# Will this change to a Trainium2 kernel pass its check?

The kernel runs 3 model parts in a row (internlm, longf, tinymoe) on the 8 cores of one Trainium2 chip. It is written with Tile and Bass and kept as a source tree under src/, which a build step joins into one file. The check builds it, runs it in the instruction-level simulator with the race detector on, and compares the outputs with a reference. The source before the change passes.

## The change

~~~diff
--- a/src/common/arena.py
+++ b/src/common/arena.py
@@ -18,7 +18,7 @@
     4: "q/k transposed of tiles 0..2, weights of a unit transposed; x1 transposed; norms; up, even",
     5: "scores, even units; internlm output, block 1; longf k of tile 0; longf up; gate, odd; added slices",
     6: "scores, odd units; longf q/v of tile 0; y0 turned back; longf down; up, odd",
-    7: "mix of a unit; gates of the expert layer; y0 of tile 0 turned back; longf down; rows of the expert layer (5 and 6 too); expert sum",
+    7: "mix of a unit; gates of the expert layer ahead of longf's units; y0 of tile 0 turned back; longf down; rows of the expert layer (5 and 6 too); expert sum",
 }
 class Places:
     def __init__(self, tensors):
--- a/src/longf/attend.py
+++ b/src/longf/attend.py
@@ -31,7 +31,8 @@
     return k.bank[7 - 4 * (u % 2)][0:64, 0:128]
 def mix_pe(k, u):
     t, h, n = where(u)
-    softmax.mix_pe(k, u, mix_bank(k, u), [k.t.vv[:, j, 64 * h : 64 * h + 64] for j in range(n // 128)], [(k.s.me, max(u - 1, FIRST_UNIT))])
+    free = [(k.s.gp, 3)] if u == FIRST_UNIT else [(k.s.me, max(u - 1, FIRST_UNIT))]
+    softmax.mix_pe(k, u, mix_bank(k, u), [k.t.vv[:, j, 64 * h : 64 * h + 64] for j in range(n // 128)], free)
 def mixed_dve(k, u):
     t, h, n = where(u)
     softmax.mixed(k, u, mix_bank(k, u), k.t.lmix[:, h, 128 * t : 128 * t + 128], k.nc.vector)
--- a/src/order/attention.py
+++ b/src/order/attention.py
@@ -3,15 +3,16 @@
 from src.longf import handover
 from src.longf import plan as lplan
 from src.longf import project as lproject
+from src.tinymoe import gates
 from src.tinymoe import plan as mplan
 def sp(k):
     plan.load(k)
     plan.load_output(k)
     lplan.load_heads(k)
+    mplan.load_small(k)
     plan.load_rest(k)
     mplan.load_pieces(k, 0, 1)
     lplan.load_small(k)
-    mplan.load_small(k)
     k.here = k.nc.sync.partition_id() == 0
 def pe(k):
     warm.ones_pe(k, 8, 6)
@@ -138,6 +139,7 @@
     attend.weigh_dve(k, 9)
     attend.mixed_dve(k, 8)
     attend.mixed_dve(k, 9)
+    gates.diagonal_dve(k)
     for b in range(3):
         output.block_dve(k, b)
 def pool(k):
--- a/src/order/longf.py
+++ b/src/order/longf.py
@@ -2,6 +2,7 @@
 from src.internlm import gather
 from src.internlm import output as first
 from src.longf import attend, handover, plan, project, scatter
+from src.tinymoe import gates
 from src.tinymoe import plan as mplan
 def sp(k):
     handover.out_sp(k)
@@ -12,6 +13,7 @@
 def pe(k):
     first.begin_pe(k, 1)
     first.early_pe(k)
+    gates.pe(k)
     for n in range(2):
         project.pe(k, n)
     warm.pe(k, 2, 7)
@@ -43,6 +45,7 @@
     for step, u in zip("xxtxttxxtxtt", (10, 11, 10, 12, 11, 12, 13, 14, 13, 15, 14, 15)):
         (attend.exp_act if step == "x" else attend.turned_act)(k, u)
 def dve(k):
+    gates.dve(k)
     for n in range(2):
         project.dve(k, n)
     steps = {"m": attend.max_dve, "w": attend.weigh_dve, "o": attend.mixed_dve}
--- a/src/order/mlp.py
+++ b/src/order/mlp.py
@@ -2,7 +2,7 @@
 from src.internlm import deliver
 from src.internlm import output as first
 from src.longf import finish, mlp, output, parts, plan, scatter
-from src.tinymoe import enter, gates
+from src.tinymoe import enter
 from src.tinymoe import plan as mplan
 def sp(k):
     scatter.out_sp(k)
@@ -20,7 +20,6 @@
     enter.sent_sp(k, (0, 1))
 def pe(k):
     first.late_pe(k)
-    gates.pe(k)
     output.begin_pe(k)
     first.begin_pe(k, 2)
     first.block_pe(k, 2, 7)
@@ -63,9 +62,7 @@
         enter.squares_act(k)
         enter.rms_act(k)
 def dve(k):
-    gates.diagonal_dve(k)
     first.dve(k, 1)
-    gates.dve(k)
     output.dve(k)
     mlp.turned_dve(k)
     first.dve(k, 2)
--- a/src/tinymoe/gates.py
+++ b/src/tinymoe/gates.py
@@ -1,11 +1,10 @@
 from src.common.types import ALU
-from src.longf.config import FIRST_UNIT, UNITS
+from src.internlm.config import UNITS
 from src.tinymoe.config import EXPERTS, TOKENS
 def diagonal_dve(k):
     dve, t, gp = k.nc.vector, k.t, k.s.gp
     k.stream.wait(dve, "gates")
     dve.wait_ge(k.s.idl, 16)
-    dve.wait_ge(k.s.xl, 1)
     dve.tensor_copy(t.gtf, t.gt).then_inc(gp, 1)
     dve.wait_ge(gp, 1)
     for e in range(EXPERTS):
@@ -14,7 +13,7 @@
 def pe(k):
     pe, t, s = k.nc.tensor, k.t, k.s
     pe.wait_ge(s.gp, 2)
-    pe.wait_ge(s.me, FIRST_UNIT + UNITS)
+    pe.wait_ge(s.me, UNITS)
     pe.matmul(k.bank[7][:, 0 : EXPERTS * TOKENS], t.ones[0:TOKENS, :], t.diag.rearrange("t e u -> t (e u)"), start=True, stop=True).then_inc(s.gq, 1)
 def dve(k):
     dve, t, s = k.nc.vector, k.t, k.s
--- a/src/tinymoe/plan.py
+++ b/src/tinymoe/plan.py
@@ -8,7 +8,7 @@
     "sg": (R2 + 19072, (128, 2, 4, 96), F32), "hid3": (R2 + 12928, (128, 2, 4, 96), BF),
     "got": (R4, (128, 8, 96), BF), "goth": (R4 + 1536, (64, 8, 96), BF), "gm": (R4 + 6400, (128, 12), BF), "gt": (R4 + 6432, (96, 5), BF),
     "gtf": (R4 + 6464, (96, 5), F32), "gb": (R4 + 6496, (128, 5, 96), F32), "xn": (R4 + 8416, (128, 384), BF), "hown": (R4 + 9184, (64, 12, 32), BF), "hx": (R1 + 14464, (64, 3, 12, 32), BF),
-    "tb": (R4 + 9952, (96, 192), BF), "onesf": (LAST, (64, 64), F32), "pickr": (LAST + 256, (64, 32), F32), "picked": (LAST + 384, (64, 12, 32), BF), "diag": (R2 + 3712, (96, 5, 96), BF),
+    "tb": (R4 + 9952, (96, 192), BF), "onesf": (LAST, (64, 64), F32), "pickr": (LAST + 256, (64, 32), F32), "picked": (LAST + 384, (64, 12, 32), BF), "diag": (R2 + 19072, (96, 5, 96), BF),
     **{f"piece{j}": (SLOTS[j % len(SLOTS)], (128, 4, 1536) if kind == "down" else (128, 12, 512), BF) for j, (kind, _) in enumerate(PIECES)},
 }
 LOCAL = "gp gq rq xs hp hw hr hs mg mu sl sb hd dw yy pd pa sm su".split()
~~~

## Review

The diff moves gates.pe and gates.dve ahead of longf's units and diag to R2 + 19072. It also drops the wait on xl and lowers the wait of gates.pe on me from FIRST_UNIT + UNITS to internlm's UNITS. This look reads src/tinymoe/gates.py, named in the diff: which tiles, semaphores and counts do diagonal_dve, pe and dve use?

~~~text
$ cat -n src/tinymoe/gates.py | sed -n '1,40p'
1	from src.common.types import ALU
2	from src.longf.config import FIRST_UNIT, UNITS
3	from src.tinymoe.config import EXPERTS, TOKENS
4	def diagonal_dve(k):
5	    dve, t, gp = k.nc.vector, k.t, k.s.gp
6	    k.stream.wait(dve, "gates")
7	    dve.wait_ge(k.s.idl, 16)
8	    dve.wait_ge(k.s.xl, 1)
9	    dve.tensor_copy(t.gtf, t.gt).then_inc(gp, 1)
10	    dve.wait_ge(gp, 1)
11	    for e in range(EXPERTS):
12	        last = dve.tensor_scalar(t.diag[:, e], t.ident[0:TOKENS, 0:TOKENS], t.gtf[:, e : e + 1], None, ALU.mult)
13	    last.then_inc(gp, 1)
14	def pe(k):
15	    pe, t, s = k.nc.tensor, k.t, k.s
16	    pe.wait_ge(s.gp, 2)
17	    pe.wait_ge(s.me, FIRST_UNIT + UNITS)
18	    pe.matmul(k.bank[7][:, 0 : EXPERTS * TOKENS], t.ones[0:TOKENS, :], t.diag.rearrange("t e u -> t (e u)"), start=True, stop=True).then_inc(s.gq, 1)
19	def dve(k):
20	    dve, t, s = k.nc.vector, k.t, k.s
21	    dve.wait_ge(s.gq, 1)
22	    dve.tensor_copy(t.gb.rearrange("p e t -> p (e t)"), k.bank[7][:, 0 : EXPERTS * TOKENS]).then_inc(s.gp, 1)
~~~

gates.py showed gp reaching 3 at line 22, gq guarding that copy, and xl at line 8 ahead of writing gtf and diag; bank 7 readers elsewhere were not shown. The next question, from the R2 and R4 placements in the diff: which tiles lie in R2, R4 and LAST, with which offsets and shapes?

~~~text
$ grep -rnE '\bR[0-9]\b|\bLAST\b' src
src/tinymoe/plan.py:1:from src.common.arena import LAST, R1, R2, R4, SLOTS
src/tinymoe/plan.py:7:    "h": (R1 + 41600, (128, 3, 12, 32), BF), "y2": (R2 + 28288, (96, 1536), BF), "part": (R2 + 3712, (128, 12, 96), BF),
src/tinymoe/plan.py:8:    "sg": (R2 + 19072, (128, 2, 4, 96), F32), "hid3": (R2 + 12928, (128, 2, 4, 96), BF),
src/tinymoe/plan.py:9:    "got": (R4, (128, 8, 96), BF), "goth": (R4 + 1536, (64, 8, 96), BF), "gm": (R4 + 6400, (128, 12), BF), "gt": (R4 + 6432, (96, 5), BF),
src/tinymoe/plan.py:10:    "gtf": (R4 + 6464, (96, 5), F32), "gb": (R4 + 6496, (128, 5, 96), F32), "xn": (R4 + 8416, (128, 384), BF), "hown": (R4 + 9184, (64, 12, 32), BF), "hx": (R1 + 14464, (64, 3, 12, 32), BF),
src/tinymoe/plan.py:11:    "tb": (R4 + 9952, (96, 192), BF), "onesf": (LAST, (64, 64), F32), "pickr": (LAST + 256, (64, 32), F32), "picked": (LAST + 384, (64, 12, 32), BF), "diag": (R2 + 3712, (96, 5, 96), BF),
src/schedule.py:8:    ("last", experts.LAST, None, {"y1": "y1d"}, ("y0 rest", "y1", "y2")),
src/internlm/output.py:4:LAST = (6, 7)
src/internlm/output.py:35:        for b in (3, 4) if rank(arm) not in LAST else ():
src/internlm/output.py:39:        for b, lo in ((6, 12), (3, 0), (4, 0)) if rank(arm) in LAST else ((6, 12),):
src/internlm/plan.py:1:from src.common.arena import A, B, R1, R4
src/internlm/plan.py:6:    "gain": (R1, (128, 16), BF), "cs": (R1 + 32, (128, 2, 5, 64), BF), "ssq": (R1 + 1312, (128, 8), F32), "rms": (R1 + 1344, (128, 8), F32),
src/internlm/plan.py:7:    "lnv": (R1 + 1376, (128, 8), F32), "stat": (R1 + 1408, (128, 16, 4), F32), "rot": (R1 + 1664, (128, 2, 4, 3, 64), F32),
src/internlm/plan.py:8:    "qk": (R1 + 7808, (128, 2, 3, 128), BF), "qkT": (R1 + 9344, (128, 3, 640), BF), "v": (R1 + 13184, (128, 5, 128), BF), "hT": (R1 + 14464, (128, 2, 16, 128), BF),
src/internlm/plan.py:9:    "p": (R1 + 22656, (128, 2, 640), BF), "pn": (R1 + 25216, (128, 2, 640), BF), "pT": (R1 + 27776, (128, 2, 640), BF),
src/internlm/plan.py:10:    "mine": (R1 + 30336, (128, 5, 256), BF), "xo": (R1 + 32896, (128, 1024), BF), "xo0": (R1 + 34944, (32, 1024), BF),
src/internlm/plan.py:11:    "yT": (R1 + 36992, (128, 8, 128), BF), "yT0": (R1 + 39040, (128, 8, 32), BF), "yn": (R1 + 39552, (128, 1024), BF), "yn0": (R1 + 30336, (32, 1024), BF),
src/internlm/plan.py:12:    "junk": (R4, (128, 2048), BF),
src/common/arena.py:3:R1 = CONST + 3136
src/common/arena.py:4:R2 = R1 + 43904
src/common/arena.py:5:R4 = R2 + 41504
src/common/arena.py:6:A = R4 + 10336
src/common/arena.py:10:LAST = C + 3 * PIECE
src/common/arena.py:11:assert LAST + 1152 <= 229344
src/common/arena.py:12:SLOTS = [A, A + PIECE, A + 2 * PIECE, R1 + 1664, *(zone + n * PIECE for zone in (B, C) for n in range(3))]
src/order/experts.py:37:ARRIVAL, LAST = (deliver.arrived_sp,), (deliver.rest_sp, finish.arrived_sp)
src/longf/plan.py:1:from src.common.arena import C, R2
src/longf/plan.py:6:    "q": (R2, (128, 2, 256), BF), "kk": (R2 + 1024, (128, 2, 384), BF), "vv": (R2 + 2560, (128, 3, 192), BF),
src/longf/plan.py:7:    "lx": (R2 + 3712, (128, 2, 2, 3, 128), BF), "lown": (R2 + 8320, (128, 2, 3, 64), BF), "lmix": (R2 + 9088, (64, 3, 256), BF),
src/longf/plan.py:8:    "mixo": (R2 + 10624, (128, 6, 64), BF), "tmp": (R2 + 11392, (128, 384), F32), "x1": (R2 + 12928, (128, 384), F32),
src/longf/plan.py:9:    "x1b": (R2 + 14464, (128, 384), BF), "x1T": (R2 + 15232, (128, 3, 2, 64), BF), "xg": (R2 + 16000, (128, 4, 3, 2, 64), BF), "hid": (R2 + 19072, (128, 6, 256), BF),
src/longf/plan.py:10:    "part2": (R2 + 22144, (128, 2, 768), BF), "w3": (R2 + 22144, (128, 6, 128), BF), "got2": (R2 + 28288, (128, 4, 384), BF), "x1l": (R2 + 31360, (128, 384), BF),
src/longf/plan.py:11:    "y1b": (R2 + 34432, (128, 384), BF), "rows": (R2 + 35200, (128, 1536), BF), "vec": (R2 + 38272, (128, 4, 384), BF),
src/longf/plan.py:12:    "bn": (R2 + 41408, (128, 6), F32), "mv": (R2 + 41440, (128, 2), F32),
src/longf/plan.py:13:    "ln": (R2 + 41472, (128, 8), F32),
~~~

The placements answered: diag at the new R2 + 19072 shares its start with hid and sg, and the old R2 + 3712 shares it with lx and part; gt and gb lie in R4, where junk starts at R4. From the diff's hunk on src/tinymoe/plan.py: what does load_small load, and under which waits?

~~~text
$ cat -n src/tinymoe/plan.py | sed -n '1,60p'
1	from src.common.arena import LAST, R1, R2, R4, SLOTS
2	from src.common.stream import SHORT
3	from src.common.types import BF, F32
4	from src.internlm.config import TILES
5	from src.tinymoe.config import CHUNKS, PIECES
6	PLACES = {
7	    "h": (R1 + 41600, (128, 3, 12, 32), BF), "y2": (R2 + 28288, (96, 1536), BF), "part": (R2 + 3712, (128, 12, 96), BF),
8	    "sg": (R2 + 19072, (128, 2, 4, 96), F32), "hid3": (R2 + 12928, (128, 2, 4, 96), BF),
9	    "got": (R4, (128, 8, 96), BF), "goth": (R4 + 1536, (64, 8, 96), BF), "gm": (R4 + 6400, (128, 12), BF), "gt": (R4 + 6432, (96, 5), BF),
10	    "gtf": (R4 + 6464, (96, 5), F32), "gb": (R4 + 6496, (128, 5, 96), F32), "xn": (R4 + 8416, (128, 384), BF), "hown": (R4 + 9184, (64, 12, 32), BF), "hx": (R1 + 14464, (64, 3, 12, 32), BF),
11	    "tb": (R4 + 9952, (96, 192), BF), "onesf": (LAST, (64, 64), F32), "pickr": (LAST + 256, (64, 32), F32), "picked": (LAST + 384, (64, 12, 32), BF), "diag": (R2 + 3712, (96, 5, 96), BF),
12	    **{f"piece{j}": (SLOTS[j % len(SLOTS)], (128, 4, 1536) if kind == "down" else (128, 12, 512), BF) for j, (kind, _) in enumerate(PIECES)},
13	}
14	LOCAL = "gp gq rq xs hp hw hr hs mg mu sl sb hd dw yy pd pa sm su".split()
15	REMOTE = [*(f"x5r{r}" for r in range(3)), "x6r0", "x6r1", "x7r"]
16	SENT = ["x5s", "x6s", "x7s"]
17	EARLY = 8
18	def room(k, j):
19	    s = k.s
20	    if j == 0:
21	        return [(s.tx, 6), (s.sq, 9)]
22	    if j < 3:
23	        return [(s.tx, 2 * TILES), (s.sq, 3 * TILES), (s.acc, TILES)]
24	    if j == 3:
25	        return [(s.pv, 10)]
26	    if j < 7:
27	        return [(s.oo, 2)]
28	    if j < 10:
29	        return [(s.lo, 1), (s.up, 3), (s.dn, 2)][: j - 6]
30	    return [(s.mg, 1), (s.mu, 1), (s.mg, 2), (s.mu, 2), (s.dw, 1)][j - 10 : j - 9]
31	def load_small(k):
32	    k.stream.load("gates", (k.t.gt, k.ins["tinymoe_gates"][:]))
33	    k.stream.load("gm", (k.t.gm, k.ins["tinymoe_g_m"].rearrange("(p c) -> p c", c=CHUNKS)))
34	def parts_of(k, j):
35	    kind, e = PIECES[j]
36	    dst, src = getattr(k.t, f"piece{j}"), k.ins["tinymoe_w_" + kind][e]
37	    if kind == "down":
38	        src, step = src.rearrange("(f p) n -> p f n", p=128), 1
39	    else:
40	        src, step = src.rearrange("(p c) n -> p c n", c=CHUNKS), 2 if j < EARLY else 4
41	    return [(dst[:, c : c + step], src[:, c : c + step]) for c in range(0, dst.shape[1], step)]
42	def load_parts(k, j, lo, hi):
43	    name, parts = f"piece{j}", parts_of(k, j)
44	    if lo == 0:
45	        for sem, value in room(k, j):
46	            k.nc.sync.wait_ge(sem, value)
47	        k.stream.book(name, len(parts))
48	    for n, part in list(zip(k.stream.numbers[name], parts))[lo:hi]:
49	        k.stream.start(n, *part, 2 * SHORT if 0 < j < 3 else SHORT if j < EARLY else None)
50	def load_pieces(k, lo, hi):
51	    for j in range(lo, hi):
52	        load_parts(k, j, 0, CHUNKS)
~~~

load_small loads gt and gm through k.stream.load with no wait of its own, while load_parts, when lo is 0, waits on the counts that room lists and books numbers. The load now stands earlier, and the diff's gates wait depends on it. This look reads src/common/stream.py, imported at line 2: how are numbers, slots and semaphore counts bound to load order?

~~~text
$ cat -n src/common/stream.py | sed -n '1,70p'
1	RING, SHORT = 16, 1024
2	class Stream:
3	    def __init__(self, nc, tc):
4	        self.nc, self.ring = nc, [tc.alloc_semaphore(f"ring{n}") for n in range(RING)]
5	        self.numbers, self.next = {}, 0
6	    def book(self, name, count):
7	        assert name not in self.numbers, name
8	        self.numbers[name] = range(self.next, self.next + count)
9	        self.next += count
10	        return self.numbers[name]
11	    def start(self, n, dst, src, cut=None):
12	        if n >= RING:
13	            self.nc.sync.wait_ge(self.ring[n % RING], 16 * (n // RING))
14	        self.nc.sync.dma_start(dst, src, max_dma_last_dim=cut).then_inc(self.ring[n % RING], 16)
15	    def load(self, name, *parts, cut=None):
16	        for n, (dst, src) in zip(self.book(name, len(parts)), parts):
17	            self.start(n, dst, src, cut)
18	    def wait(self, engine, *names):
19	        for name in names:
20	            for part in range(len(self.numbers[name])):
21	                self.wait_part(engine, name, part)
22	    def wait_part(self, engine, name, part):
23	        n = self.numbers[name][part]
24	        engine.wait_ge(self.ring[n % RING], 16 * (n // RING + 1))
~~~

stream.py answered: a number starts after the one 16 earlier has landed (lines 12-14), and waits go by name (lines 18-24), so a new load order moves numbers consistently once booked. From the diff's hunk on src/order/attention.py: where does the DVE stand around diagonal_dve?

~~~text
$ cat -n src/order/attention.py | sed -n '92,152p'
92	    attend.exp_act(k, 7)
93	    attend.turned_act(k, 6)
94	    attend.exp_act(k, 8)
95	    attend.turned_act(k, 7)
96	    attend.exp_act(k, 9)
97	    attend.turned_act(k, 8)
98	    attend.turned_act(k, 9)
99	def dve(k):
100	    for i in range(2):
101	        for b in range(2):
102	            turn.dve(k, i, b)
103	    project.products_dve(k, 0)
104	    turn.dve(k, 2, 0)
105	    turn.dve(k, 2, 1)
106	    for i in range(2, 5):
107	        u = 2 * (i - 2)
108	        project.products_dve(k, i - 1)
109	        if u:
110	            attend.mixed_dve(k, u - 1)
111	        attend.max_dve(k, u)
112	        attend.max_dve(k, u + 1)
113	        if i == 2:
114	            turn.dve(k, i + 1, 0)
115	        attend.weigh_dve(k, u)
116	        if i == 3:
117	            turn.dve(k, i + 1, 0)
118	        if i == 2:
119	            turn.dve(k, i + 1, 1)
120	        attend.weigh_dve(k, u + 1)
121	        if i == 3:
122	            turn.dve(k, i + 1, 1)
123	        if i < 4:
124	            attend.mixed_dve(k, u)
125	    project.products_dve(k, 4)
126	    project.sums(k, 4, 1, k.nc.vector)
127	    attend.mixed_dve(k, 4)
128	    attend.max_dve(k, 6)
129	    attend.max_dve(k, 7)
130	    attend.mixed_dve(k, 5)
131	    attend.weigh_dve(k, 6)
132	    attend.max_dve(k, 8)
133	    attend.weigh_dve(k, 7)
134	    attend.max_dve(k, 9)
135	    attend.mixed_dve(k, 6)
136	    attend.weigh_dve(k, 8)
137	    attend.mixed_dve(k, 7)
138	    attend.weigh_dve(k, 9)
139	    attend.mixed_dve(k, 8)
140	    attend.mixed_dve(k, 9)
141	    for b in range(3):
142	        output.block_dve(k, b)
143	def pool(k):
144	    consts.pool(k)
145	    for half in range(2):
146	        project.sums(k, 0, half, k.nc.gpsimd)
147	    for half in range(2):
148	        project.sums(k, 1, half, k.nc.gpsimd)
149	    for half in range(2):
150	        project.sums(k, 2, half, k.nc.gpsimd)
151	    gather.pool(k, 1)
152	    for half in range(2):
~~~

On the DVE, diagonal_dve would come after mixed_dve 9 (line 140) and before block_dve (line 142); the sp part was not in these lines. From the diff's hunk on src/order/longf.py, whose context has warm.pe(k, 2, 7) after the new gates.pe: what do PE and DVE run between gates.pe and the first mix_pe?

~~~text
$ cat -n src/order/longf.py | sed -n '1,62p'
1	from src.common import warm
2	from src.internlm import gather
3	from src.internlm import output as first
4	from src.longf import attend, handover, plan, project, scatter
5	from src.tinymoe import plan as mplan
6	def sp(k):
7	    handover.out_sp(k)
8	    mplan.load_pieces(k, 1, 2)
9	    plan.load_output(k)
10	    mplan.load_pieces(k, 2, 3)
11	    plan.load_up(k)
12	def pe(k):
13	    first.begin_pe(k, 1)
14	    first.early_pe(k)
15	    for n in range(2):
16	        project.pe(k, n)
17	    warm.pe(k, 2, 7)
18	    for u in (10, 11, 12):
19	        attend.scores_pe(k, u)
20	    attend.turn_pe(k, 10)
21	    first.block_pe(k, 1, 5, 0, 6)
22	    attend.turn_pe(k, 11)
23	    attend.mix_pe(k, 10)
24	    first.block_pe(k, 1, 5, 6, 12)
25	    attend.turn_pe(k, 12)
26	    attend.mix_pe(k, 11)
27	    first.block_pe(k, 1, 5, 12, 16)
28	    attend.mix_pe(k, 12)
29	    for u in (13, 14, 15):
30	        attend.scores_pe(k, u)
31	    first.block_pe(k, 1, 6, 0, 4)
32	    attend.turn_pe(k, 13)
33	    first.block_pe(k, 1, 6, 4, 8)
34	    attend.turn_pe(k, 14)
35	    attend.mix_pe(k, 13)
36	    first.block_pe(k, 1, 6, 8, 12)
37	    attend.turn_pe(k, 15)
38	    attend.mix_pe(k, 14)
39	    attend.mix_pe(k, 15)
40	def act(k):
41	    for n in range(2):
42	        project.act(k, n)
43	    for step, u in zip("xxtxttxxtxtt", (10, 11, 10, 12, 11, 12, 13, 14, 13, 15, 14, 15)):
44	        (attend.exp_act if step == "x" else attend.turned_act)(k, u)
45	def dve(k):
46	    for n in range(2):
47	        project.dve(k, n)
48	    steps = {"m": attend.max_dve, "w": attend.weigh_dve, "o": attend.mixed_dve}
49	    for step, u in zip("mmwmwowoommwmwowoo", (10, 11, 10, 12, 11, 10, 12, 11, 12, 13, 14, 13, 15, 14, 13, 15, 14, 15)):
50	        steps[step](k, u)
51	def pool(k):
52	    handover.sent_pool(k)
53	    handover.halo_pool(k)
54	    gather.first_pool(k)
55	    scatter.pool(k)
56	PROGRAMS = (sp, pool, pe, act, dve)
~~~

Between the new gates.pe and mix_pe 10 the PE runs project.pe 0 and 1, warm.pe(k, 2, 7), scores of units 10 to 12, turns of units 10 and 11 and part of an output block, and gates.dve heads this DVE program. Hazards: warm overwriting bank 7 before gates.dve copies it, diag against hid, the idl and gates waits, and gp. From warm.pe: is 7 a bank there, what is written, under which wait?

~~~text
$ cat -n src/common/warm.py | sed -n '1,30p'
1	def ones_pe(k, count, bank):
2	    k.nc.tensor.wait_ge(k.s.con, 1)
3	    rows = k.t.ones.unsqueeze(1).to_broadcast([128, 4, 128])
4	    for _ in range(count):
5	        k.nc.tensor.matmul(k.bank[bank], k.t.ones, rows, start=True, stop=True)
6	def pe(k, count, bank):
7	    rows = k.t.ident.unsqueeze(1).to_broadcast([128, 4, 128])
8	    for _ in range(count):
9	        k.nc.tensor.matmul(k.bank[bank], k.t.ident, rows, start=True, stop=True)
~~~

Lines 6-9 answer it: warm.pe fills the named bank, here 7, with matmuls and no wait, so only project.pe could order it behind the bank 7 copy of gates.dve. From the calls at order/longf.py lines 15-17 and 46-47: does project.pe 0 or 1 wait on something the DVE raises in project.dve, after gates.dve?

~~~text
$ cat -n src/longf/project.py | sed -n '1,60p'
1	from src.common.matmul import accumulate
2	from src.common.types import ACT, ALU
3	from src.longf.config import B_3, B_K, B_Q, B_V, CHUNKS, SCALE, X_IN
4	ORDER = (1, 0)
5	KBANK, QBANK = (2, 5), (3, 6)
6	def join_pool(k):
7	    g, t = k.nc.gpsimd, k.t
8	    k.stream.wait(g, "heads")
9	    for n, w in enumerate((t.wq2, t.wk2)):
10	        g.tensor_copy(t.w3[:, :, 64 * n : 64 * n + 64], w[:, :, 128:192]).then_inc(k.s.wj, 1)
11	def pe(k, n):
12	    pe, t, s, l = k.nc.tensor, k.t, k.s, ORDER[n]
13	    if n == 0:
14	        k.stream.wait(pe, "heads", "biases")
15	        pe.wait_ge(s.ex, 10)
16	        pe.wait_ge(s.yb0, 3)
17	        pe.wait_ge(s.wj, 2)
18	    ones, row = t.ones[64:65, :], lambda at, lo, hi: t.rows[64:65, at + lo : at + hi]
19	    kacc, qacc = k.bank[KBANK[n]], k.bank[QBANK[n]]
20	    biases = [(kacc[:, 0:128], row(B_K, 0, 128), ones), (kacc[:, 128:256], row(B_3, 0, 128), ones), (qacc[:, 0:128], row(B_Q, 0, 128), ones), (qacc[:, 128:320], ones, row(B_V, 0, 192))]
21	    for j, (out, left, right) in enumerate(biases):
22	        pe.matmul(out, left, right, start=j % 2 == 0, stop=False, skip_group_check=True)
23	    x = [t.lx[:, l, c // 3, c % 3] for c in range(CHUNKS)]
24	    order = [c + h for c in range(3) for h in (0, 3)]
25	    for n, c in enumerate(order):
26	        if n % 2 == 0:
27	            pe.wait_ge(getattr(s, f"x2r{l}{c}"), X_IN)
28	        ends = n == CHUNKS - 1
29	        pe.matmul(kacc[:, 0:128], t.wk2[:, c, 0:128], x[c], start=False, stop=ends, skip_group_check=True)
30	        last = pe.matmul(kacc[:, 128:256], t.w3[:, c], x[c], start=False, stop=ends, skip_group_check=True)
31	    last.then_inc(s.lk, 1)
32	    accumulate(pe, qacc[:, 0:128], ((t.wq2[:, c, 0:128], x[c]) for c in order), new=False)
33	    accumulate(pe, qacc[:, 128:320], ((x[c], t.wv2[:, c]) for c in order), new=False).then_inc(s.lq, 1)
34	def dve(k, n):
35	    dve, t, l, acc = k.nc.vector, k.t, ORDER[n], k.bank[KBANK[n]]
36	    here = slice(128 * l, 128 * l + 128)
37	    dve.wait_ge(k.s.lk, n + 1)
38	    dve.tensor_copy(t.kk[:, 0, here], acc[:, 0:128])
39	    dve.tensor_copy(t.kk[0:64, 1, here], acc[64:128, 128:256])
40	    dve.tensor_scalar(t.q[0:64, 1, here], acc[0:64, 128:256], SCALE, None, ALU.mult).then_inc(k.s.ld, 1)
41	def act(k, n):
42	    a, t, l, acc = k.nc.scalar, k.t, ORDER[n], k.bank[QBANK[n]]
43	    a.wait_ge(k.s.lq, n + 1)
44	    a.activation(t.q[:, 0, 128 * l : 128 * l + 128], acc[:, 0:128], ACT.Copy, scale=SCALE)
45	    a.copy(t.vv[:, l], acc[:, 128:320]).then_inc(k.s.la, 1)
~~~

project.pe waits on the loads, ex, yb0, wj and x2r counts (lines 14-17, 27), while project.dve raises ld, which project.pe does not wait on. From those names and from gp, gq, me and idl of gates.py: who raises each, and does any increment come after gates.dve or reach gp's counts from elsewhere?

~~~text
$ grep -rnE '\b(yb0|wj|gp|gq|me|ex|idl)\b.*|"x2r|x2r\{' src
src/tinymoe/gates.py:5:    dve, t, gp = k.nc.vector, k.t, k.s.gp
src/tinymoe/gates.py:7:    dve.wait_ge(k.s.idl, 16)
src/tinymoe/gates.py:9:    dve.tensor_copy(t.gtf, t.gt).then_inc(gp, 1)
src/tinymoe/gates.py:10:    dve.wait_ge(gp, 1)
src/tinymoe/gates.py:13:    last.then_inc(gp, 1)
src/tinymoe/gates.py:16:    pe.wait_ge(s.gp, 2)
src/tinymoe/gates.py:17:    pe.wait_ge(s.me, FIRST_UNIT + UNITS)
src/tinymoe/gates.py:18:    pe.matmul(k.bank[7][:, 0 : EXPERTS * TOKENS], t.ones[0:TOKENS, :], t.diag.rearrange("t e u -> t (e u)"), start=True, stop=True).then_inc(s.gq, 1)
src/tinymoe/gates.py:21:    dve.wait_ge(s.gq, 1)
src/tinymoe/gates.py:22:    dve.tensor_copy(t.gb.rearrange("p e t -> p (e t)"), k.bank[7][:, 0 : EXPERTS * TOKENS]).then_inc(s.gp, 1)
src/tinymoe/reduce.py:15:            me, moves = rank(arm), {}
src/tinymoe/reduce.py:16:            for odd in (me % 2, 1 - me % 2):
src/tinymoe/reduce.py:18:                moves[2 * group + odd] = [(t.got[:, me], t.part[:, whole], 0), (t.goth[:, me], t.part[lo : lo + 64, 3 * group + 1], 0)]
src/tinymoe/reduce.py:19:            send_all(g, arm, moves, getattr(s, f"x6r{me // 4}"), s.x6s, NEAR)
src/tinymoe/reduce.py:37:        me = rank(arm)
src/tinymoe/reduce.py:38:        whole, half = SLICE * me + 64 * (me % 2), SLICE * me + 128 * (1 - me % 2)
src/tinymoe/reduce.py:39:        if me:
src/tinymoe/plan.py:14:LOCAL = "gp gq rq xs hp hw hr hs mg mu sl sb hd dw yy pd pa sm su".split()
src/internlm/turn.py:6:        pe.wait_ge(k.s.idl, 16)
src/internlm/output.py:16:        pe.wait_ge(s.ex, UNITS)
src/internlm/output.py:55:    dve.tensor_copy(k.t.yT[:, b], one(k, 0, b)).then_inc(s.yb0, 1)
src/internlm/plan.py:16:LOCAL = "idl con sq tx xe acc rp ra ve kt ke sc mx ex rc nm pt te pv me ob yb0 oo ys nt nv".split()
src/internlm/plan.py:42:        me = rank(arm)
src/internlm/plan.py:43:        rows = [(t.xo, 128 * tile_of(me), 128), (t.xo0, FIRST * (tile_of(me) - 1), FIRST)]
src/internlm/plan.py:44:        own = [(dst[:, to : to + n], x[r : r + m, lo : lo + n]) for dst, r, m in rows for lo, to, n in columns_of(me)]
src/internlm/plan.py:45:        lo, to, n = columns_of(me)[0]
src/internlm/attend.py:14:        free = [(k.s.ex, u - 1)] if u >= 2 else []
src/internlm/attend.py:26:    free = [(k.s.ex, 9)] if u == 9 else [(k.s.te, u), (k.s.ke, min(u // GROUP + 1, 3))]
src/internlm/attend.py:32:    softmax.mix_pe(k, u, k.bank[7][:, 0:128], [k.t.v[:, j] for j in range(i + 1)], [(k.s.ve, i + 1), (k.s.me, u)])
src/internlm/deliver.py:8:    pe.wait_ge(s.gp, 3)
src/internlm/deliver.py:25:        me = rank(arm)
src/internlm/deliver.py:26:        if me not in ranks:
src/internlm/deliver.py:29:        first = FIRST * (tile_of(me) - 1)
src/internlm/deliver.py:30:        for lo, at, n in columns_of(me):
src/internlm/deliver.py:31:            send(g, to_any(arm, 0), t.y0[128 * tile_of(me) : 128 * tile_of(me) + 128, lo : lo + n], t.yn[:, at : at + n], s.y0r, s.y0s)
src/internlm/gather.py:7:        g.wait_ge(s.me, GROUP * (i + 1))
src/internlm/gather.py:8:        me = rank(arm)
src/internlm/gather.py:9:        to = t.mixT[:, me].rearrange("e h t -> e (h t)")
src/internlm/gather.py:10:        send_all(g, arm, {peer: [(to, t.mine[:, i], 0)] for peer in order(me) if i == tile_of(peer)}, s.x1r1, s.x1s)
src/internlm/gather.py:14:        g.wait_ge(s.me, GROUP)
(84 lines in all)
~~~

The listing, cut at 40 of 84 lines, showed gp and gq raised in gates.py in its printed part, deliver.py waiting on gp 3, and yb0 raised at output.py line 55; raisers of wj and x2r fell outside it. From line 55: is yb0 raised by block_dve, ahead of gates.dve?

~~~text
$ cat -n src/internlm/output.py | sed -n '1,75p'
1	from src.common.matmul import accumulate
2	from src.common.routes import IDS, rank
3	from src.internlm.config import BLOCKS, CHUNKS, FIRST, MIX0_IN, MIX1_IN, STEPS, UNITS, block
4	LAST = (6, 7)
5	def blocks(k, n):
6	    lo, hi, bank = STEPS[n]
7	    return k.bank[bank][:, 0 : 128 * (hi - lo)].rearrange("p (b t) -> p b t", t=128)
8	def one(k, n, b):
9	    return blocks(k, n)[:, b - STEPS[n][0]] if n else k.bank[STEPS[0][2][b]][:, 0:128]
10	def first_blocks(k):
11	    return k.bank[STEPS[2][2]][:, 128 : 128 + FIRST * BLOCKS].rearrange("p (b t) -> p b t", t=FIRST)
12	def begin_pe(k, n):
13	    pe, t, s, (lo, hi, _) = k.nc.tensor, k.t, k.s, STEPS[n]
14	    if n == 0:
15	        k.stream.wait(pe, "xo", "wo_first")
16	        pe.wait_ge(s.ex, UNITS)
17	    elif n == 1:
18	        k.stream.wait(pe, "wo_rest")
19	        pe.wait_ge(s.te, UNITS)
20	    else:
21	        pe.wait_ge(s.ys, 1)
22	    for b in range(lo, hi):
23	        pe.matmul(one(k, n, b), block(t.xo, b), t.ident, start=n == 0 or b == lo, stop=False, skip_group_check=True)
24	    if n == 0:
25	        pe.wait_ge(s.x1r1, MIX1_IN)
26	def block_pe(k, n, b, first=0, end=CHUNKS):
27	    t = k.t
28	    pairs = ((block(t.wo[:, c], b), t.mixT[:, c // 2, c % 2]) for c in range(first, end))
29	    last = accumulate(k.nc.tensor, one(k, n, b), pairs, new=False, done=end == CHUNKS)
30	    if n == 0:
31	        last.then_inc(k.s.ob, 1)
32	    return last
33	def early_pe(k):
34	    for arm in k.nc.tensor.switch_core_id(n=IDS):
35	        for b in (3, 4) if rank(arm) not in LAST else ():
36	            block_pe(k, 1, b)
37	def late_pe(k):
38	    for arm in k.nc.tensor.switch_core_id(n=IDS):
39	        for b, lo in ((6, 12), (3, 0), (4, 0)) if rank(arm) in LAST else ((6, 12),):
40	            last = block_pe(k, 1, b, lo)
41	        last.then_inc(k.s.oo, 1)
42	def first_pe(k, lo, hi):
43	    pe, t, y = k.nc.tensor, k.t, first_blocks(k)
44	    if lo == 0:
45	        pe.wait_ge(k.s.x1r0, MIX0_IN)
46	    for b in range(lo, hi):
47	        x, ident = block(t.xo0, b), t.ident[0:FIRST, 0:FIRST]
48	        pe.matmul(y[:, b], x, ident, start=False, stop=False, skip_group_check=True)
49	        last = accumulate(pe, y[:, b], ((block(t.wo[:, c], b), t.mixT0[:, c // 2, c % 2]) for c in range(CHUNKS)), new=False)
50	    if hi == BLOCKS:
51	        last.then_inc(k.s.oo, 1)
52	def block_dve(k, b):
53	    dve, s = k.nc.vector, k.s
54	    dve.wait_ge(s.ob, b + 1)
55	    dve.tensor_copy(k.t.yT[:, b], one(k, 0, b)).then_inc(s.yb0, 1)
56	def dve(k, n):
57	    dve, t, (lo, hi, _) = k.nc.vector, k.t, STEPS[n]
58	    dve.wait_ge(k.s.oo, n)
59	    last = dve.tensor_copy(t.yT[:, lo:hi], blocks(k, n))
60	    if n == 2:
61	        last = dve.tensor_copy(t.yT0, first_blocks(k))
62	    last.then_inc(k.s.ys, 1)
~~~

output.py answered: block_dve raises yb0 (line 55), and the change leaves its calls ahead of gates.dve; which banks STEPS names was not shown. The same file takes its banks from STEPS, and project.pe waits on x2r and wj. Which banks does STEPS name, is 7 among them, and who sends x2r or touches ob, lk and ld?

~~~text
$ grep -rnE 'STEPS =|STEPS, |x2[rs]|s\.(ob|ld|lk|wj)\b|^UNITS|^FIRST_UNIT|UNITS.* = |bank\[7|join_pool' src
src/tinymoe/gates.py:18:    pe.matmul(k.bank[7][:, 0 : EXPERTS * TOKENS], t.ones[0:TOKENS, :], t.diag.rearrange("t e u -> t (e u)"), start=True, stop=True).then_inc(s.gq, 1)
src/tinymoe/gates.py:22:    dve.tensor_copy(t.gb.rearrange("p e t -> p (e t)"), k.bank[7][:, 0 : EXPERTS * TOKENS]).then_inc(s.gp, 1)
src/tinymoe/enter.py:32:            out = k.bank[7][32 * h : 32 * h + 32, ROWS * c : ROWS * c + ROWS]
src/tinymoe/enter.py:46:    k.nc.vector.tensor_copy(k.t.picked.rearrange("p c t -> p (c t)"), k.bank[7][0:64, 0 : ROWS * CHUNKS]).then_inc(k.s.hw, 1)
src/internlm/config.py:6:UNITS = TILES * GROUP
src/internlm/config.py:10:STEPS = ((0, 3, (0, 5, 2)), (3, 7, 1), (7, 8, 1))
src/internlm/output.py:3:from src.internlm.config import BLOCKS, CHUNKS, FIRST, MIX0_IN, MIX1_IN, STEPS, UNITS, block
src/internlm/output.py:31:        last.then_inc(k.s.ob, 1)
src/internlm/output.py:54:    dve.wait_ge(s.ob, b + 1)
src/internlm/attend.py:32:    softmax.mix_pe(k, u, k.bank[7][:, 0:128], [k.t.v[:, j] for j in range(i + 1)], [(k.s.ve, i + 1), (k.s.me, u)])
src/internlm/attend.py:35:    mix, mine = k.bank[7][:, 0:128], k.t.mine[:, i]
src/order/attention.py:156:    lproject.join_pool(k)
src/longf/handover.py:11:        send_all(g, arm, {peer: [(t.lx[:, l, me % 2, b], t.yT[:, b], 0)] for peer in order(me)[::2]}, getattr(s, f"x2r{l}{b}"), s.x2s)
src/longf/handover.py:15:        g.wait_ge(s.ld, 1)
src/longf/handover.py:22:                g.wait_ge(getattr(s, f"x2r{l}{b}"), X_IN)
src/longf/handover.py:30:            k.nc.sync.wait_ge(k.s.ld, 1)
src/longf/handover.py:35:    k.nc.gpsimd.wait_ge(k.s.x2s, X_OUT)
src/longf/config.py:8:FIRST_UNIT = 10
src/longf/config.py:9:UNITS = 6
src/longf/project.py:6:def join_pool(k):
src/longf/project.py:10:        g.tensor_copy(t.w3[:, :, 64 * n : 64 * n + 64], w[:, :, 128:192]).then_inc(k.s.wj, 1)
src/longf/project.py:17:        pe.wait_ge(s.wj, 2)
src/longf/project.py:27:            pe.wait_ge(getattr(s, f"x2r{l}{c}"), X_IN)
src/longf/project.py:31:    last.then_inc(s.lk, 1)
src/longf/project.py:37:    dve.wait_ge(k.s.lk, n + 1)
src/longf/project.py:40:    dve.tensor_scalar(t.q[0:64, 1, here], acc[0:64, 128:256], SCALE, None, ALU.mult).then_inc(k.s.ld, 1)
src/longf/plan.py:18:REMOTE = [*(f"x2r{l}{b}" for l in range(2) for b in range(3)), "x2h", *(f"x{n}{r}" for n in ("3r", "4b") for r in range(4)), "x4r", "y1r"]
src/longf/plan.py:19:SENT = ["x2s", "x2hs", "x3s", "x4s", "x4bs", "y1s"]
src/longf/attend.py:12:        free = [(k.s.ld, 2), (k.s.la, 2), (k.s.con, RANKED)]
src/longf/attend.py:31:    return k.bank[7 - 4 * (u % 2)][0:64, 0:128]
~~~

STEPS uses banks 0, 5, 2 and 1, so 7 is not among them; handover.py line 11 sends yT under x2r, output.py line 31 raises ob, project.py lines 31 and 40 raise lk and ld. The longf UNITS is 6, FIRST_UNIT 10. From line 11: what does the pool engine wait on before that send, and can any of it follow gates.dve on any core?

~~~text
$ cat -n src/longf/handover.py | sed -n '1,40p'
1	from src.common.exchange import send_all
2	from src.common.routes import IDS, order, rank
3	from src.internlm.config import tile_of
4	from src.longf.config import HALO, LOCAL_TILE, LOCAL_TOKEN, X_IN, X_OUT
5	def pool(k, b):
6	    g, t, s = k.nc.gpsimd, k.t, k.s
7	    for arm in g.switch_core_id(n=IDS):
8	        g.wait_ge(s.yb0, b + 1)
9	        me = rank(arm)
10	        l = LOCAL_TILE[me // 4][tile_of(me)]
11	        send_all(g, arm, {peer: [(t.lx[:, l, me % 2, b], t.yT[:, b], 0)] for peer in order(me)[::2]}, getattr(s, f"x2r{l}{b}"), s.x2s)
12	def halo_pool(k):
13	    g, t, s = k.nc.gpsimd, k.t, k.s
14	    for arm in g.switch_core_id(n=IDS):
15	        g.wait_ge(s.ld, 1)
16	        g.wait_ge(s.la, 1)
17	        me = rank(arm)
18	        inner = [(t.kk[:, 0, 256:384], t.kk[:, 0, 128:256], 0), (t.kk[0:64, 1, 256:384], t.kk[0:64, 1, 128:256], 0), (t.vv[:, 2], t.vv[:, 1], 0)]
19	        send_all(g, arm, {me ^ 4: inner}, s.x2h, s.x2hs)
20	        for l in range(2):
21	            for b in range(3):
22	                g.wait_ge(getattr(s, f"x2r{l}{b}"), X_IN)
23	        l, lo = divmod(LOCAL_TOKEN[me], 128)
24	        g.tensor_copy(t.lown, t.lx[:, l, :, :, lo : lo + 64]).then_inc(s.xl, 1)
25	def out_sp(k):
26	    for arm in k.nc.sync.switch_core_id(n=IDS):
27	        if rank(arm) < 4:
28	            k.nc.sync.wait_ge(k.s.yb0, 3)
29	        else:
30	            k.nc.sync.wait_ge(k.s.ld, 1)
31	            k.nc.sync.wait_ge(k.s.la, 1)
32	def halo_out_sp(k):
33	    k.nc.sync.wait_ge(k.s.x2hs, HALO)
34	def sent_pool(k):
35	    k.nc.gpsimd.wait_ge(k.s.x2s, X_OUT)
~~~

handover.py answered: before its x2r send the pool waits on yb0 (line 8), raised by block_dve ahead of gates.dve; the ld wait at line 15 follows in halo_pool. So nothing read orders warm.pe after the bank 7 copy. The raiser of idl and the softmax.py waits stayed unread. Does the check report the bank 7 pair as a race?

## Verdict

1. The change puts the gates matmul and its copy ahead of longf's units, moves diag to R2 + 19072 and loads gates earlier.
2. Before, gates.pe stood in order/mlp.py, after warm.pe(k, 2, 7) and the mixes. Now it precedes project.pe 0, project.pe 1 and warm.pe (order/longf.py 15-17).
3. Risk that weighs most: gates.py 22 reads bank 7 on the DVE, while warm.py 6-9 writes bank 7 on the PE without a wait. The waits of project.py 14-17 and 27 are on loads, ex, yb0, wj and x2r. yb0 rises in block_dve (output.py 55), ahead of gates.dve; the x2r send waits on yb0 (handover.py 8-11); wj rises in join_pool (project.py 10). None of these lines follows gates.dve. The gp 3 wait of mix_pe 10 comes after warm.pe, so it is too late. The pair is unordered.
4. Bank 7 before gates.pe: internlm mixes use it (attend.py 32), and the me wait for UNITS likely covers their readers; STEPS names banks 0, 5, 2 and 1.
5. Loads: waits go by name (stream.py 18-24), and load_small has no wait of its own.
6. diag shares R2 + 19072 with hid and sg; their writers were not read, so this stays open, likely harmless because mlp comes later.
7. The raiser of idl was not read; open, likely harmless.
8. Result: data race on bank 7.

Forecast: data race.

## The check

~~~text
tile_stack_internlm_longf_tinymoe.py: 44 modules, 1685 lines
E   concourse.bass_interp.WorkerRaceCondition: Worker process crashed during simulation: 1 (exit code 1), 2 (exit code 1), 7 (exit code 1), 8 (exit code 1)
E   Worker 1 raised bass_rust.PsumBankConflict: PSUM bank conflict (core 0): PE WRITE(banks) and the earlier DVE READ(banks) both use PSUM bank 7, partitions 0-31, and nothing orders them: the earlier instruction is DVE instruction #81 and engine PE is only synchronized with DVE instructions through #80. Two engines may not access one 2048-byte PSUM bank within the same 32-partition quadrant at the same time, reads included and whether or not their bytes overlap (here partitions 0-127 on DVE and 0-127 on PE): the bank is one single-ported RAM per partition and the hardware does not arbitrate. On trn2 the NEFF runs to completion and NRT reports TRAINIUM_NC_ERROR_TYPE_PSUM_COLLISION (NRT_EXEC_COMPLETED_WITH_ERR, code 1004), a colliding read can return corrupted data and a colliding Activation or DVE write is mostly dropped; measured for every pairing of a PE write, an Activation read or write and a DVE read or write in one block, clean across quadrants and across banks. Order the two with a semaphore wait, or put them on different banks. (neuron-cc's scheduler fences such pairs, in a p
E   Prior Instruction I-15214 : DVE TensorCopy wait:S[go1]>=1 out=[dt.float32@timed_kernel/gb_175_set:[[480, 128], [1, 480]]] in=[dt.float32@banks_set+3584:[[4096, 128], [1, 480]]]  update:S[gp]++1 layer=timed_kernel
E   Current Instruction I-15064 :  PE Matmult out=[dt.float32@banks_set+3584:[[4096, 128], [1, 512]]] in=[dt.bfloat16@timed_kernel/ident_94_set:[[128, 128], [0, 4], [1, 128]], dt.bfloat16@timed_kernel/ident_94_set:[[128, 128], [1, 128]]] start_tensor_calc=True stop_tensor_calc=True tile_size=(128, 128) tile_position=(0, 0)  layer=timed_kernel
E   Prior READ AP: PhysicalAccessPattern(ap=[[4096, 128], [1, 480]], offset=3584, dtype=dt.float32, dynamic_ap_info=None, memref='banks', memsetref='banks_set', shape_register=None, bass_ap=None)
E   Current WRITE AP: PhysicalAccessPattern(ap=[[4096, 128], [1, 512]], offset=3584, dtype=dt.float32, dynamic_ap_info=None, memref='banks', memsetref='banks_set', shape_register=None, bass_ap=None)
E   Prior Instruction Traceback:
E     File "test_sim_stack_internlm_longf_tinymoe.py", line 1161, in test_tile_stack_internlm_longf_tinymoe
E       _rtest()
E     File "test_sim_stack_internlm_longf_tinymoe.py", line 867, in test_tile_stack_internlm_longf_tinymoe
E       _ret = tile_stack_internlm_longf_tinymoe_kernel(tc, ins, outs)
E     File "src/main.py:45, in tile_stack_internlm_longf_tinymoe_kernel
E       section(k, name, programs, begun and getattr(k.s, begun), {n: getattr(k.s, sem) for n, sem in outputs.items()})
E     File "src/main.py:25, in section
E       program(k)
E     File "src/order/longf.py:48, in order_longf__dve
E       tinymoe_gates__dve(k)
E     File "src/tinymoe/gates.py:21, in tinymoe_gates__dve
E       dve.tensor_copy(t.gb.rearrange("p e t -> p (e t)"), k.bank[7][:, 0 : tinymoe_config__EXPERTS * tinymoe_config__TOKENS]).then_inc(s.gp, 1)
E   Current Instruction Traceback:
E     File "test_sim_stack_internlm_longf_tinymoe.py", line 1161, in test_tile_stack_internlm_longf_tinymoe
E       _rtest()
E     File "test_sim_stack_internlm_longf_tinymoe.py", line 867, in test_tile_stack_internlm_longf_tinymoe
E       _ret = tile_stack_internlm_longf_tinymoe_kernel(tc, ins, outs)
E     File "src/main.py:45, in tile_stack_internlm_longf_tinymoe_kernel
E       section(k, name, programs, begun and getattr(k.s, begun), {n: getattr(k.s, sem) for n, sem in outputs.items()})
E     File "src/main.py:25, in section
E       program(k)
E     File "src/order/longf.py:19, in order_longf__pe
E       common_warm__pe(k, 2, 7)
E     File "src/common/warm.py:9, in common_warm__pe
E       k.nc.tensor.matmul(k.bank[bank], k.t.ident, rows, start=True, stop=True)
E   (The other workers' errors are in this exception's `raised`, and on stderr.)
1 failed
~~~

## Finding the cause

The check answered: the gates.dve copy and the warm.pe matmul conflict on bank 7. gates.pe also used to wait for me 16, and the earlier listing showed deliver.py line 8 waiting on gp 3, which is now raised before longf's mixes. From that line: which bank does deliver write there, and does another wait cover the last mix readers?

~~~text
$ cat -n src/internlm/deliver.py | sed -n '1,35p'
1	from src.common.exchange import send
2	from src.common.routes import CORES, EIGHT, IDS, rank, to_any
3	from src.internlm.config import BLOCKS, FIRST, MIX1_OUT, columns_of, tile_of
4	from src.internlm.gather import sent_first
5	def pe(k):
6	    pe, t, s = k.nc.tensor, k.t, k.s
7	    pe.wait_ge(s.ys, 2)
8	    pe.wait_ge(s.gp, 3)
9	    for src, bank, n in ((t.yT, 6, 128), (t.yT0, 7, FIRST)):
10	        for b in range(BLOCKS):
11	            last = pe.transpose(k.bank16[bank][0:n, 128 * b : 128 * b + 128], src[:, b], t.ident)
12	        last.then_inc(s.nt, 1)
13	def act(k):
14	    a, t, s = k.nc.scalar, k.t, k.s
15	    a.wait_ge(s.x1s, MIX1_OUT)
16	    sent_first(k, a)
17	    for n, (dst, bank, rows) in enumerate(((t.yn, 6, 128), (t.yn0, 7, FIRST))):
18	        a.wait_ge(s.nt, n + 1)
19	        src = k.bank16[bank][0:rows]
20	        a.copy(dst[:, 0:384].rearrange("t (q b) -> t b q", b=3), src[:, 0:384].rearrange("t (b q) -> t b q", b=3))
21	        a.copy(dst[:, 384:1024], src[:, 384:1024]).then_inc(s.nv, 1)
22	def pool(k, ranks):
23	    g, t, s = k.nc.gpsimd, k.t, k.s
24	    for arm in g.switch_core_id(n=IDS):
25	        me = rank(arm)
26	        if me not in ranks:
27	            continue
28	        g.wait_ge(s.nv, 2)
29	        first = FIRST * (tile_of(me) - 1)
30	        for lo, at, n in columns_of(me):
31	            send(g, to_any(arm, 0), t.y0[128 * tile_of(me) : 128 * tile_of(me) + 128, lo : lo + n], t.yn[:, at : at + n], s.y0r, s.y0s)
32	            send(g, to_any(arm, 0), t.y0[first : first + FIRST, lo : lo + n], t.yn0[:, at : at + n], s.y0r, s.y0s)
33	def arrived_sp(k):
34	    sp, s = k.nc.sync, k.s
35	    sp.wait_ge(s.y0s, EIGHT * 4)
~~~

The change removes the me wait at 16 and gates.pe from order/mlp.py, so later PE work there may have leaned on them. From the diff's hunk on that file: what do PE and DVE run after late_pe?

~~~text
$ cat -n src/order/mlp.py | sed -n '1,80p'
1	from src.common import warm
2	from src.internlm import deliver
3	from src.internlm import output as first
4	from src.longf import finish, mlp, output, parts, plan, scatter
5	from src.tinymoe import enter
6	from src.tinymoe import plan as mplan
7	def sp(k):
8	    scatter.out_sp(k)
9	    plan.load_down(k)
10	    mplan.load_parts(k, 3, 0, 2)
11	    mlp.out_sp(k)
12	    mplan.load_parts(k, 3, 2, 6)
13	    mplan.load_pieces(k, 4, 5)
14	    mplan.load_parts(k, 5, 0, 3)
15	    parts.out_sp(k)
16	    mplan.load_parts(k, 5, 3, 6)
17	    mplan.load_pieces(k, 6, 7)
18	    enter.sent_sp(k, (2,))
19	    mplan.load_parts(k, 7, 0, 2)
20	    enter.sent_sp(k, (0, 1))
21	def pe(k):
22	    first.late_pe(k)
23	    output.begin_pe(k)
24	    first.begin_pe(k, 2)
25	    first.block_pe(k, 2, 7)
26	    output.pe(k)
27	    first.first_pe(k, 0, 1)
28	    output.pair_pe(k)
29	    first.first_pe(k, 1, 4)
30	    mlp.turn_pe(k)
31	    first.first_pe(k, 4, 8)
32	    warm.pe(k, 1, 5)
33	    deliver.pe(k)
34	    for q in range(3):
35	        mlp.up_pe(k, q)
36	    for tile in range(2):
37	        for q in range(3):
38	            mlp.down_pe(k, tile, q)
39	    parts.begin_pe(k)
40	    warm.pe(k, 3, 5)
41	    parts.add_pe(k)
42	    finish.pe(k)
43	    for _ in enter.owners(k.nc.tensor):
44	        warm.pe(k, 4, 5)
45	        enter.pick_pe(k)
46	        enter.pair_pe(k)
47	        warm.pe(k, 3, 5)
48	        enter.spread_scale_pe(k)
49	        warm.pe(k, 15, 5)
50	    enter.idle_pe(k, 16, 5)
51	def act(k):
52	    output.act(k)
53	    k.nc.scalar.preload_act_table_set("gelu_apprx_tanh_and_others")
54	    deliver.act(k)
55	    for q in range(3):
56	        mlp.gelu_act(k, q)
57	    k.nc.scalar.preload_act_table_set("natural_log_exp_and_others")
58	    for tile in range(2):
59	        parts.copy(k, tile, k.nc.scalar)
60	    finish.act(k)
61	    for _ in enter.owners(k.nc.scalar):
62	        enter.squares_act(k)
63	        enter.rms_act(k)
64	def dve(k):
65	    first.dve(k, 1)
66	    output.dve(k)
67	    mlp.turned_dve(k)
68	    first.dve(k, 2)
69	    output.rest_dve(k)
70	    for tile in range(2):
71	        parts.copy(k, tile, k.nc.vector)
72	    finish.dve(k)
73	    for _ in enter.owners(k.nc.vector):
74	        enter.picked_dve(k)
75	        enter.scale_dve(k)
76	        enter.scaled_dve(k)
77	def pool(k):
78	    mlp.share_pool(k)
79	    deliver.pool(k, range(4, 8))
80	    parts.pool(k, 0)
~~~

deliver.pe waits for ys 2 (deliver.py line 7), and ys rises in first.dve after longf's mixes on the DVE, so its bank 7 write stays ordered. In order/mlp.py output.begin_pe and output.pe follow late_pe where gates.pe stood. From line 23: which banks and tiles does longf's output use, and with which waits, now that the me 16 wait is gone?

~~~text
$ cat -n src/longf/output.py | sed -n '1,60p'
1	from src.common import layernorm
2	from src.common.consts import PAIR
3	from src.common.types import ALU
4	from src.longf.config import CHUNKS, FIRST_UNIT, HALF, HEADS, MIX_IN, UNITS
5	def rows(k):
6	    return [k.bank[0][64 * h : 64 * h + 64, 0:HALF] for h in range(2)]
7	def begin_pe(k):
8	    pe, t, s, y = k.nc.tensor, k.t, k.s, rows(k)
9	    k.stream.wait(pe, "bo", "wo2")
10	    pe.wait_ge(s.ex, FIRST_UNIT + UNITS)
11	    pe.wait_ge(s.con, PAIR)
12	    pe.wait_ge(s.xl, 1)
13	    for h in range(2):
14	        pe.matmul(y[h], t.ones[0:1, 0:64], t.rows[0:1, 768 + HALF * h : 768 + HALF * h + HALF], start=True, stop=False, skip_group_check=True)
15	    for c in range(3):
16	        for h in range(2):
17	            pe.matmul(y[h].rearrange("t (q c) -> t c q", c=3)[:, c], t.lown[:, h, c], t.ident, start=False, stop=False, skip_group_check=True)
18	def pe(k):
19	    pe, t, s, y = k.nc.tensor, k.t, k.s, rows(k)
20	    for c in range(CHUNKS):
21	        for core in {2 * c // HEADS, (2 * c + 1) // HEADS}:
22	            pe.wait_ge(getattr(s, f"x3r{core}"), MIX_IN)
23	        for h in range(2):
24	            last = pe.matmul(y[h], t.mixo[:, c], t.wo2[:, c, HALF * h : HALF * h + HALF], start=False, stop=c == CHUNKS - 1, skip_group_check=True)
25	    last.then_inc(s.lo, 1)
26	def pair_pe(k):
27	    layernorm.pair_pe(k, 0)
28	def dve(k):
29	    dve, t, s, y = k.nc.vector, k.t, k.s, k.bank[0][:, 0:HALF]
30	    k.stream.wait(dve, "vec")
31	    dve.wait_ge(s.lo, 1)
32	    layernorm.stats_dve(k, 0, y)
33	    layernorm.spread_dve(k, 0)
34	    layernorm.centre_dve(k, y, t.vec[:, 0])
35	    layernorm.scale_dve(k, 0, 1, t.x1b, t.vec[:, 1]).then_inc(s.xb, 1)
36	def rest_dve(k):
37	    layernorm.scale_dve(k, 0, 1, k.t.x1, k.t.vec[:, 1]).then_inc(k.s.xf, 1)
38	    k.nc.vector.wait_ge(k.s.xf, 1)
39	    k.nc.vector.tensor_tensor(k.t.x1l, k.t.x1, k.t.x1b, ALU.subtract).then_inc(k.s.xf, 1)
40	def act(k):
41	    layernorm.deviation_act(k, 0)
~~~

begin_pe and pe of longf's output write bank 0, and begin_pe has its own ex and xl waits (lines 10 and 12), and first.begin_pe 2 waits on ys 1, so PE work after it stays behind the mixes. The earlier listing was cut, and gp 3 now rises before longf's units. Who else waits on gp or gq?

~~~text
$ grep -rnE '\.(gp|gq)\b|t\.(diag|gtf|gb|gt)\b' src
src/tinymoe/gates.py:5:    dve, t, gp = k.nc.vector, k.t, k.s.gp
src/tinymoe/gates.py:8:    dve.tensor_copy(t.gtf, t.gt).then_inc(gp, 1)
src/tinymoe/gates.py:11:        last = dve.tensor_scalar(t.diag[:, e], t.ident[0:TOKENS, 0:TOKENS], t.gtf[:, e : e + 1], None, ALU.mult)
src/tinymoe/gates.py:15:    pe.wait_ge(s.gp, 2)
src/tinymoe/gates.py:17:    pe.matmul(k.bank[7][:, 0 : EXPERTS * TOKENS], t.ones[0:TOKENS, :], t.diag.rearrange("t e u -> t (e u)"), start=True, stop=True).then_inc(s.gq, 1)
src/tinymoe/gates.py:20:    dve.wait_ge(s.gq, 1)
src/tinymoe/gates.py:21:    dve.tensor_copy(t.gb.rearrange("p e t -> p (e t)"), k.bank[7][:, 0 : EXPERTS * TOKENS]).then_inc(s.gp, 1)
src/tinymoe/experts.py:31:    gate = t.gb[:, e].unsqueeze(1).to_broadcast([128, BLOCKS, TOKENS])
src/tinymoe/plan.py:32:    k.stream.load("gates", (k.t.gt, k.ins["tinymoe_gates"][:]))
src/internlm/deliver.py:8:    pe.wait_ge(s.gp, 3)
src/longf/attend.py:34:    free = [(k.s.gp, 3)] if u == FIRST_UNIT else [(k.s.me, max(u - 1, FIRST_UNIT))]
~~~

diag now starts where hid and sg start, at R2 + 19072, and that pair stayed open in the review because their writers were not read. From the placements in the two plan files: which lines write hid and sg, on which engine, and behind which step of the PE?

~~~text
$ grep -rnE 't\.(hid|sg|xg)\b' src
src/tinymoe/experts.py:27:    a.activation(k.t.sg[:, e % 2].rearrange("p f t -> p (f t)"), rows(k, "gate", e), ACT.Silu).then_inc(s.sl, 1)
src/tinymoe/experts.py:32:    dve.tensor_tensor(t.sg[:, e % 2], t.sg[:, e % 2], gate, ALU.mult).then_inc(s.sb, 1)
src/tinymoe/experts.py:38:    dve.tensor_tensor(t.hid3[:, e % 2], t.sg[:, e % 2], up, ALU.mult).then_inc(s.hd, 1)
src/longf/mlp.py:22:        own = (t.xg[:, me % MATES].rearrange("p c h t -> p (c h t)"), t.x1T.rearrange("p c h t -> p (c h t)"), 0)
src/longf/mlp.py:39:        pairs = ((t.wu[:, c, lo : lo + 128], t.xg[:, :, c % 3, c // 3]) for c in range(CHUNKS))
src/longf/mlp.py:44:    k.nc.scalar.activation(k.t.hid[:, 2 * q : 2 * q + 2].rearrange("p f t -> p (f t)"), k.bank[ROWS[q]], ACT.Gelu_apprx_tanh).then_inc(k.s.ge, 1)
src/longf/mlp.py:62:            last = pe.matmul(y[:, lo:hi], t.hid[:, f, 128 * tile : 128 * tile + 128], t.wd[:, f, lo:hi], start=False, stop=f == HIDDEN - 1, skip_group_check=True)
~~~

warm.pe has callers in several order files, and a repair would sit beside the call at order/longf.py or choose a bank there. From common/warm.py lines 1-9: which calls of warm exist in src, with which counts and banks, and does any other name bank 7?

~~~text
$ grep -rnE 'warm\.' src
src/tinymoe/enter.py:13:        warm.pe(k, 0 if rank(arm) < SOURCES else count, bank)
src/order/experts.py:10:    warm.pe(k, 2, 2)
src/order/experts.py:17:    warm.pe(k, 7, 3)
src/order/longf.py:19:    warm.pe(k, 2, 7)
src/order/mlp.py:32:    warm.pe(k, 1, 5)
src/order/mlp.py:40:    warm.pe(k, 3, 5)
src/order/mlp.py:44:        warm.pe(k, 4, 5)
src/order/mlp.py:47:        warm.pe(k, 3, 5)
src/order/mlp.py:49:        warm.pe(k, 15, 5)
src/order/attention.py:18:    warm.ones_pe(k, 8, 6)
src/order/attention.py:20:    warm.ones_pe(k, 6, 6)
src/order/attention.py:23:    warm.ones_pe(k, 4, 6)
src/order/attention.py:50:    warm.pe(k, 3, 3)
src/order/attention.py:53:    warm.pe(k, 4, 3)
src/order/attention.py:59:    warm.pe(k, 2, 6)
src/order/attention.py:61:    warm.pe(k, 2, 6)
src/order/attention.py:64:    warm.pe(k, 2, 6)
src/order/attention.py:66:    warm.pe(k, 2, 6)
~~~

gp waits stand in gates.py, deliver.py line 8 and attend.py line 34; hid is written by the scalar engine in longf/mlp.py line 44, from up banks filled by later PE work. Of the warm calls, order/longf.py line 19 names bank 7. Does a gp 3 wait ahead of that call order the pair and let the check pass?

The check names PSUM bank 7 on core 0: the DVE TensorCopy of gates.dve into gb (src/tinymoe/gates.py line 21) and the PE Matmult of warm.pe (src/common/warm.py line 9), called at src/order/longf.py line 19. The change put gates.pe ahead of project.pe, so the gates product lies in bank 7 when warm.pe(k, 2, 7) writes the whole bank. None of the waits read in project.pe depends on the gates copy: yb0 is raised in block_dve, ahead of gates.dve on the DVE, the x2r send waits on yb0, and wj is raised in join_pool. The gp 3 wait that the change added stands in mix_pe of unit 10, after warm.pe. Hence the PE is ordered behind DVE instruction 80 but not behind 81, the copy. The moved gates.pe call set it off.

~~~diff
--- a/src/order/longf.py
+++ b/src/order/longf.py
@@ -16,6 +16,7 @@
     gates.pe(k)
     for n in range(2):
         project.pe(k, n)
+    k.nc.tensor.wait_ge(k.s.gp, 3)
     warm.pe(k, 2, 7)
     for u in (10, 11, 12):
         attend.scores_pe(k, u)
~~~

The check likely passes. The PE then reaches warm.pe after the gates copy has raised gp to 3, and that copy needs gq from gates.pe, which stands earlier on the PE, so no cycle of waits arises. deliver.pe stays ordered behind the mixes through ys 2.

~~~text
tile_stack_internlm_longf_tinymoe.py: 44 modules, 1686 lines
Relative error of output 0 in the simulator: 3.439e-03
Relative error of output 1 in the simulator: 5.693e-03
Relative error of output 2 in the simulator: 6.909e-03
1 passed
~~~

## Why

In src/order/longf.py the change puts gates.pe, which writes bank 7, ahead of project.pe and warm.pe(k, 2, 7). gates.dve copies bank 7 into gb on the DVE and raises gp to 3. warm.pe overwrites bank 7 without a wait, yb0 in project.pe comes from block_dve, ahead of gates.dve, and the gp wait of mix_pe 10 comes after warm.pe. The check raised PsumBankConflict: PE was synchronized with DVE only through instruction 80, and the copy was 81. With only a gp 3 wait added before warm.pe, the check passed.

In the source before the change and in these runs, warm.pe's write to bank 7 held where an earlier PE wait needed a DVE increment at or after the preceding DVE read of that bank (yb0 before, gp 3 in the repair), and failed where none did.

Read before the verdict: src/tinymoe/gates.py:1-40, src/tinymoe/plan.py:1-60, src/common/stream.py:1-70, src/order/attention.py:92-152, src/order/longf.py:1-62, src/common/warm.py:1-30, src/longf/project.py:1-60, src/internlm/output.py:1-75, src/longf/handover.py:1-40.
